# Will this change to a Trainium2 kernel pass its check?

The kernel runs 3 model parts in a row (qformer, siglip, santa) on the 8 cores of one Trainium2 chip. It is written with Tile and Bass and kept as a source tree under src/, which a build step joins into one file. The check builds it, runs it in the instruction-level simulator with the race detector on, and compares the outputs with a reference. The source before the change passes.

## The change

~~~diff
--- a/src/common/setup.py
+++ b/src/common/setup.py
@@ -20,15 +20,20 @@
         for view, source in qformer_load.first_vectors(k, k.stack):
             act.dma_start(out=view, in_=source).then_inc(k.setup_sem, 16)
         k.pid = sp.partition_id()
-        first, *others = qformer_load.own_vectors(k, p, k.stack, half)
-        for view, source in others:
-            sp.dma_start(out=view, in_=source).then_inc(k.setup_sem, 16)
+        parts = qformer_load.own_vectors(k, p, k.stack, half)
+        weights = qformer_load.own_weights(k, p)
+        for i, (t, view, source) in enumerate(weights):
+            if i == 2:
+                for v, x in parts:
+                    sp.dma_start(out=v, in_=x).then_inc(k.setup_sem, 16)
+            sp.dma_start(out=view, in_=source).then_inc(k.w_sems[i], 16)
+            s.counted(k.w_sems[i], 16, t)
         s.counted(k.setup_sem, 16 * len(k.stack.parts), k.stack.raw)
         c.fill(k, s)
         heads.zeros(k, s, p)
         s.pool.settle()
         s.pool.did(nc.gpsimd.memset(k.stack3.raw[:], 0.0))
-    return first
+        qformer_load.later_vectors(k, p, k.stack2)
 def more_vectors(k, name, queue, sem, stack, extra=()):
     parts = [*stack.parts, *[x for _, *xs in extra for x in xs]]
     with Section(k, name) as s:
--- a/src/common/vectors.py
+++ b/src/common/vectors.py
@@ -5,13 +5,16 @@
         self.rows, self.used, self.at, self.parts = rows, 0, {}, []
         self.raw = put(name + "_raw", [rows, 128], dtype)
         self.cols = put(name + "_cols", [128, rows], F32)
-    def add(self, name, src, rows, width=128, start=0, same_rows=False):
-        if not same_rows:
-            self.at[name] = (self.used, rows)
-            self.used += rows
-        r0 = self.at[name][0]
+    def add(self, name, src, rows, width=128, start=0, spread=None):
+        if name not in self.at:
+            n = 4 if spread else rows
+            self.at[name] = (self.used, n)
+            self.used += n
+        first, step = spread or (0, 1)
+        r0 = self.at[name][0] + first
         assert self.used <= self.rows, name
-        self.parts.append((self.raw[r0 : r0 + rows, start : start + width], src.rearrange("(r w) -> r w", w=width)))
+        out = self.raw[r0 : r0 + step * (rows - 1) + 1 : step, start : start + width]
+        self.parts.append((out, src.rearrange("(r w) -> r w", w=width)))
     def turn(self, k, s, bank):
         ps = k.arena.bank(bank, BF)[:, 0 : self.rows]
         a = s.pe.did(k.nc.tensor.transpose(ps, self.raw[:], k.consts.ident[0 : self.rows, 0 : self.rows]))
--- a/src/qformer/cross_attention.py
+++ b/src/qformer/cross_attention.py
@@ -3,12 +3,13 @@
 from src.qformer import heads
 from src.qformer.config import SCALE
 from src.qformer.plan import CROSS
+def queries(k, s, p):
+    ps = k.arena.bank(3)[:, 0:256]
+    a = s.pe.did(chain(k.nc, ps, [(p.w_cq[:, j, :], blocks_of(p.x_all[0], 32, j)) for j in range(6)]))
+    heads.queries(k, s, p, ps, a, "q_b_cq", 1)
 def run(k, s, p):
-    ps = k.arena.bank(5)[:, 0:256]
-    a = s.pe.did(chain(k.nc, ps, [(p.w_cq[:, j, :], blocks_of(p.x_all[0], 32, j)) for j in range(6)]))
-    marks = heads.queries(k, s, p, ps, a, "q_b_cq", 1)
     kT = p.kT[:].rearrange("p r c -> p (r c)")
-    units = [(p.qz[:, u, :], kT, marks[u]) for u in range(3)]
+    units = [(p.qz[:, u, :], kT, []) for u in range(3)]
     a = attend(k, s, units, 8, (heads.whole(lambda t: p.v[:, t, :]), []), SCALE, CROSS, k.attn.views(3, 8), heads.finish(k, s, p))
     s.hand(p.mix_give, a)
 
--- a/src/qformer/inputs.py
+++ b/src/qformer/inputs.py
@@ -8,9 +8,8 @@
     for g, (rows, tokens, slots) in enumerate(((96, slice(0, 12), slice(0, 8)), (80, slice(12, 32), slice(0, 4)), (80, slice(12, 32), slice(4, 8)))):
         ps, ins = turn_blocks(k, [p.x_nat[g][:, 128 * j : 128 * j + 128] for j in range(6)], g, rows)
         a = s.pe.did(ins)
-        line, copy = (s.act, nc.scalar.copy) if g == 1 else (s.dve, nc.vector.tensor_copy)
-        line.wait(a)
-        marks.append(line.did(copy(xT[:, :, slots, tokens], ps.rearrange("p j (c i) -> p j c i", c=slots.stop - slots.start))))
+        s.dve.wait(a)
+        marks.append(s.dve.did(nc.vector.tensor_copy(xT[:, :, slots, tokens], ps.rearrange("p j (c i) -> p j c i", c=slots.stop - slots.start))))
     return marks
 def turn_own(k, s, p, bank):
     ps, ins = turn_blocks(k, [p.x_own[:, 128 * j : 128 * j + 128] for j in range(6)], bank, 32)
--- a/src/qformer/layer.py
+++ b/src/qformer/layer.py
@@ -17,39 +17,57 @@
             line.wait(a)
         b = heads.mask_bias(k, s, p, "q_b_q", 0)
         s.act.wait(b)
-        self_attention.run(k, s, p, self_attention.project(k, s, p, marks), lambda s: memory.turn(k, s, p, a))
+        self_attention.run(k, s, p, self_attention.project(k, s, p, marks))
+        warm(k, 4)
     k.x.scatter("mix0", p.mix_got[0][:], p.mix_give[:])
 def first_out(k, p):
     with Section(k, "q_out0") as s:
-        k.norm.meet(s, p.r, p.x_give, p.xb)
+        k.norm.meet(s, p.r, p.x_give, p.xb, p.memT)
         s.pe.meet(p.w_o, 0, 1, 2)
         own = inputs.turn_own(k, s, p, 3)
+        a = memory.turn(k, s, p)
+        s.pe.wait(a)
         keys = lambda b, *tiles: memory.keys(k, s, p, b, tiles)
-        keys(0, 0, 1)
         ps, a = project(k, s, lambda c: p.w_o[:, c, :], lambda c: p.mix_got[0][:, c, :], 8, 6, 0)
         marks = []
         def rest(s):
+            marks.append(keys(0, 2, 3))
             memory.keys_out(k, s, p, 0, marks[-1])
-            memory.keys_out(k, s, p, 1, keys(1, 0, 1, 2, 3))
-        fill = [lambda s: keys(0, 2), lambda s: marks.append(keys(0, 3)), rest]
+            marks.append(keys(1, 0, 1, 2, 3))
+        fill = [lambda s: keys(0, 0), lambda s: keys(0, 1), rest]
         residual.close(k, s, p, ps, (a, own), ("q_g_a", "q_b_a", None), fill)
+        memory.keys_out(k, s, p, 1, marks[-1])
     k.x.gather("x0", p.x_all[0][:], p.x_give[:].rearrange("p j t -> p (j t)"))
     k.x.scatter("k", p.kT[:], p.k_give[:])
-def values(k, p):
-    with Section(k, "q_values") as s:
+def cross_queries(k, p):
+    with Section(k, "q_cross_q") as s:
+        s.pe.meet(p.w_cq, *MEMORY)
         a = k.stack2.turn(k, s, 4)
         s.dve.wait(a)
         s.dve.did(k.nc.vector.tensor_tensor(p.xb[:], p.xb[:], k.wide("q_b_co", 32), ALU.add))
         s.pool.wait(a)
-        heads.mask_bias(k, s, p, "q_b_cq", 1)
-        memory.values(k, s, p)
+        a = heads.mask_bias(k, s, p, "q_b_cq", 1)
+        s.act.wait(a)
+        memory.values(k, s, p, 0)
+        cross_attention.queries(k, s, p)
+        memory.values(k, s, p, 1)
     k.x.scatter("v", p.v[:], p.v_give[:])
 def cross_half(k, p):
     with Section(k, "q_cross") as s:
-        k.attn.meet(s, p.mix_give, p.qz)
-        s.pe.meet(p.w_cq, p.kT, *CROSS.banks())
+        k.attn.meet(s, p.mix_give)
+        s.pe.meet(p.kT, *CROSS.banks())
         cross_attention.run(k, s, p)
     k.x.scatter("mix1", p.mix_got[1][:], p.mix_give[:])
+def second_out(k, p):
+    with Section(k, "q_out1") as s:
+        k.norm.meet(s, p.r, p.x_give, p.xb)
+        s.pe.meet(p.w_co, 0, 1, 2)
+        warm(k, 8)
+        ps, a = project(k, s, lambda c: p.w_co[:, c, :], lambda c: p.mix_got[1][:, c, :], 8, 6, 0)
+        fill = [lambda s: warm(k, 2), lambda s: warm(k, 3), lambda s: warm(k, 14)]
+        residual.close(k, s, p, ps, (a,), ("q_g_c", "q_b_c", "q_b_down"), fill)
+        k.nc.scalar.preload_act_table_set("gelu_apprx_tanh_and_others")
+    k.x.gather("x1", p.x_all[1][:], p.x_give[:].rearrange("p j t -> p (j t)"))
 def ffn(k, p, beside):
     with Section(k, "q_ffn") as s:
         beside(s)
@@ -63,16 +81,6 @@
         k.stack3.turn(k, s, 6)
         warm(k, 12)
     k.x.scatter("y", p.y_got[:], p.y_give[:])
-def second_out(k, p):
-    with Section(k, "q_out1") as s:
-        k.norm.meet(s, p.r, p.x_give, p.xb)
-        s.pe.meet(p.w_co, 0, 1, 2)
-        warm(k, 8)
-        ps, a = project(k, s, lambda c: p.w_co[:, c, :], lambda c: p.mix_got[1][:, c, :], 8, 6, 0)
-        fill = [lambda s: warm(k, 2), lambda s: warm(k, 3), lambda s: warm(k, 14)]
-        residual.close(k, s, p, ps, (a,), ("q_g_c", "q_b_c", "q_b_down"), fill)
-        k.nc.scalar.preload_act_table_set("gelu_apprx_tanh_and_others")
-    k.x.gather("x1", p.x_all[1][:], p.x_give[:].rearrange("p j t -> p (j t)"))
 def close(k, s, p):
     k.norm.meet(s, p.r, p.y0T)
     s.pe.meet(*range(5))
--- a/src/qformer/load.py
+++ b/src/qformer/load.py
@@ -8,12 +8,15 @@
         stack.add("q_" + n, k.ins["qformer_" + n][:], 6)
     return list(stack.parts)
 def own_vectors(k, p, stack, half):
-    own = own_columns(k.pid)
-    n = len(stack.parts)
+    own, n = own_columns(k.pid), len(stack.parts)
     for name in ("b_k", "b_q"):
         stack.add("q_" + name, k.ins["qformer_" + name][own], 1)
     stack.add("mask", half[k.pid, :], 1)
-    return [(p.row_v[:], k.ins["qformer_b_v"][own].unsqueeze(0)), *stack.parts[n:]]
+    return stack.parts[n:]
+def own_weights(k, p):
+    own = own_columns(k.pid)
+    parts = [(t, t[:], blocks(k, n)[:, :, own]) for n, t in (("w_k", p.w_k), ("w_q", p.w_q), ("w_v", p.w_v))]
+    return [*parts, (p.row_v, p.row_v[:], k.ins["qformer_b_v"][own].unsqueeze(0))]
 def later_vectors(k, p, stack):
     i = k.ins
     stack.add("q_b_cq", i["qformer_b_cq"][own_columns(k.pid)], 1)
@@ -25,28 +28,23 @@
     st.load(p.rows, (p.rows[:, 0:768], row("b_ck")), (p.rows[:, 768:1536], row("b_cv")))
 def tokens(k, p):
     return [(t[:], k.ins["qformer_x"][lo:hi, :]) for t, (lo, hi) in zip(p.x_nat, ((0, 96), (96, 176), (176, 256)))]
-def first(k, p, st, row_v):
-    x, own = k.ins["qformer_x"], own_columns(k.pid)
-    for n, t in (("w_q", p.w_q), ("w_v", p.w_v)):
-        st.load(t, (t[:], blocks(k, n)[:, :, own]))
-    st.load(p.row_v, row_v)
+def first(k, p, st):
+    x = k.ins["qformer_x"]
+    st.load(p.x_own, (p.x_own[0:12, :], x[bass.ds(k.pid * 12, 12), :]), (p.x_own[12:32, :], x[bass.ds(k.pid * 20 + 96, 20), :]))
     st.load(p.mem_nat, (p.mem_nat[:], k.ins["qformer_mem"][:, :]))
-    st.load(p.x_own, (p.x_own[0:12, :], x[bass.ds(k.pid * 12, 12), :]), (p.x_own[12:32, :], x[bass.ds(k.pid * 20 + 96, 20), :]))
     memory_rows(k, p, st)
     out_weights(k, "w_o", p.w_o, st)
 def out_weights(k, name, t, st):
     src = k.ins["qformer_" + name].rearrange("(j r) c -> r j c", r=192)
     st.load(t, *[(t[:, e::2, :], src[64 * e : 64 * e + 128, :, :]) for e in range(2)])
-def keys(k, p, st):
-    for half, t in enumerate(p.w_ck):
-        st.load(t, (t[:], blocks(k, "w_ck")[:, :, 384 * half : 384 * half + 384]))
-    st.load(p.w_cq, (p.w_cq[:], blocks(k, "w_cq")[:, :, own_columns(k.pid)]))
-def values(k, p, st):
-    for half, t in enumerate(p.w_cv):
-        st.load(t, (t[:], blocks(k, "w_cv")[:, :, 384 * half : 384 * half + 384]))
+def memory(k, p, st):
+    for name, pair in (("w_ck", p.w_ck), ("w_cv", p.w_cv)):
+        for half, t in enumerate(pair):
+            st.load(t, (t[:], blocks(k, name)[:, :, 384 * half : 384 * half + 384]))
+        if name == "w_ck":
+            st.load(p.w_cq, (p.w_cq[:], blocks(k, "w_cq")[:, :, own_columns(k.pid)]))
 def late(k, p, st):
     out_weights(k, "w_co", p.w_co, st)
     st.load(p.w_up, (p.w_up[:], blocks(k, "w_up")))
-def down_weights(k, p, st):
     st.load(p.w_down, (p.w_down[:], blocks(k, "w_down")))
 
--- a/src/qformer/memory.py
+++ b/src/qformer/memory.py
@@ -3,13 +3,13 @@
 from src.qformer.plan import MEMORY
 def starts(c):
     return c // 2 * 192 + c % 2 * 64
-def turn(k, s, p, free):
-    s.pe.wait(free)
-    for bank, (lo, hi) in ((MEMORY[0], (0, 8)), (7, (8, 11))):
+def turn(k, s, p):
+    for bank, (lo, hi) in zip(MEMORY, ((0, 8), (8, 11))):
         ps, ins = turn_blocks(k, [p.mem_nat[:, 128 * j : 128 * j + 128] for j in range(lo, hi)], bank, 128)
         a = s.pe.did(ins)
-        s.act.wait(a)
-        s.act.did(k.nc.scalar.copy(p.memT[:, lo:hi, :], ps))
+        s.dve.wait(a)
+        a = s.dve.did(k.nc.vector.tensor_copy(p.memT[:, lo:hi, :], ps))
+    return a
 def keys(k, s, p, b, tiles):
     nc, ps = k.nc, k.arena.bank(MEMORY[b])
     for t in tiles:
@@ -23,15 +23,13 @@
     ps = k.arena.bank(MEMORY[b])
     a = s.act.did(k.nc.scalar.copy(p.k_give[:, 4 * b : 4 * b + 4, :], ps.rearrange("p (s r) -> p s r", r=128)))
     s.hand(MEMORY[b], a)
-def values(k, s, p):
+def values(k, s, p, b):
     nc = k.nc
-    for b, bank in enumerate(MEMORY):
-        ps = k.arena.bank(bank)[:, 0:384]
-        chain(nc, ps, [(p.memT[:, j, :], p.w_cv[b][:, j, :]) for j in range(11)], stop=False)
-        a = s.pe.did(nc.tensor.matmul(ps, lhsT=k.consts.ones[0:1, :], rhs=p.rows[:, 768 + 384 * b : 1152 + 384 * b], start=False, stop=True))
-        give = p.v_give[:].rearrange("p (j e) c -> p j e c", e=2)
-        line, copy = (s.dve, nc.vector.tensor_copy) if b else (s.act, nc.scalar.copy)
-        line.wait(a)
-        for e in range(2):
-            line.did(copy(give[:, 2 * b : 2 * b + 2, e, :], ps.rearrange("p (j c) -> p j c", c=192)[:, :, 64 * e : 64 * e + 128]))
+    ps = k.arena.bank(MEMORY[b])[:, 0:384]
+    chain(nc, ps, [(p.memT[:, j, :], p.w_cv[b][:, j, :]) for j in range(11)], stop=False)
+    a = s.pe.did(nc.tensor.matmul(ps, lhsT=k.consts.ones[0:1, :], rhs=p.rows[:, 768 + 384 * b : 1152 + 384 * b], start=False, stop=True))
+    give = p.v_give[:].rearrange("p (j e) c -> p j e c", e=2)
+    s.act.wait(a)
+    for e in range(2):
+        s.act.did(nc.scalar.copy(give[:, 2 * b : 2 * b + 2, e, :], ps.rearrange("p (j c) -> p j c", c=192)[:, :, 64 * e : 64 * e + 128]))
 
--- a/src/qformer/self_attention.py
+++ b/src/qformer/self_attention.py
@@ -24,12 +24,12 @@
             act.wait(m)
             made.append(act.did(nc.scalar.copy(p.v_self[:], vps)))
     return keys, units, values, made
-def run(k, s, p, work, last):
+def run(k, s, p, work):
     keys, units, values, made = work
     values(0)
     units = [(p.qz[:, u, :], p.kT_self[:], [keys, *units[u]]) for u in range(3)]
     groups = heads.whole(lambda t: p.v_self[:, t, :])
-    fill = [lambda s: None, lambda s: values(1), lambda s: None, lambda s: None, last]
+    fill = [lambda s: None, lambda s: values(1)]
     a = attend(k, s, units, 2, (groups, made), SCALE, SELF, k.attn.views(3, 2), heads.finish(k, s, p), fill)
     s.hand(p.mix_give, a)
 
--- a/src/santa/plan.py
+++ b/src/santa/plan.py
@@ -1,7 +1,7 @@
 from src.common.arena import BF, F32
 class Plan:
     def __init__(self, m):
-        p = m.santa.put
+        p = m.early.again().put
         self.w_k, self.w_v = p("t_w_k", [128, 16, 128], BF), p("t_w_v", [128, 16, 128], BF)
         self.w_q, self.w_o = p("t_w_q", [128, 16, 256], BF), p("t_w_o", [128, 16, 256], BF)
         p = m.kept.put
--- a/src/schedule.py
+++ b/src/schedule.py
@@ -28,7 +28,7 @@
         self.early = a.region("early", 42752)
         self.outs = a.region("outs", 24576)
         self.siglip = a.region("siglip", 29120)
-        self.santa = a.region("santa", 24576)
+        self.siglip_out = a.region("siglip_out", 20736)
         self.work = a.region("work", 62 * 1024)
         self.last = self.work.again(36 * 1024)
 class State:
@@ -46,6 +46,7 @@
         self.col, self.wide = columns.col, columns.wide
         self.stream, self.warm = Stream(self), Warm(put, BF)
         self.x_sems = [tc.alloc_semaphore(f"x{i}") for i in range(3)]
+        self.w_sems = [tc.alloc_semaphore(f"w{i}") for i in range(4)]
         self.y0_all = self.nc.dram_tensor("y0_all", [256, 768], BF)
         self.y1_all = self.nc.dram_tensor("y1_all", [256, 1152], BF)
         self.w_rest = self.nc.dram_tensor("w_rest", [128, 1152], BF)
@@ -69,42 +70,40 @@
     p, s, t = QformerPlan(m), SiglipPlan(m), SantaPlan(m)
     with tc.manual_schedule():
         k.x = Exchanges(k, NAMES, [*p.shared(), *s.shared(), *t.shared(), k.y0_all, k.y1_all])
-        row_v = setup(k, p)
-        st.load(p.w_k, (p.w_k[:], qformer_load.blocks(k, "w_k")[:, :, qformer_load.own_columns(k.pid)]))
-        qformer_load.first(k, p, st, row_v)
-        qformer_load.keys(k, p, st)
+        setup(k, p)
+        qformer_load.first(k, p, st)
+        qformer_load.memory(k, p, st)
         qformer.self_half(k, p)
-        more_vectors(k, "vectors2", k.nc.sync, k.vector_sems[0], k.stack2, qformer_load.later_vectors(k, p, k.stack2) or ())
-        qformer_load.values(k, p, st)
-        first_rows, last_rows = siglip_load.out_weights(k, s, st)
+        more_vectors(k, "vectors2", k.nc.sync, k.vector_sems[0], k.stack2)
+        siglip_load.out_rest(k, st)
         qformer.first_out(k, p)
-        qformer.values(k, p)
         st.after(p.x_all[0])
         qformer_load.late(k, p, st)
-        siglip_load.vectors(k, k.stack3)
-        more_vectors(k, "vectors3", k.nc.sync, k.vector_sems[1], k.stack3, santa_load.vectors(k, t, k.stack3))
-        siglip_load.out_rest(k, st)
+        qformer.cross_queries(k, p)
+        siglip_load.loads(k, s, st)
         qformer.cross_half(k, p)
         st.after(p.mix_got[1])
-        qformer_load.down_weights(k, p, st)
-        siglip_load.loads(k, s, st)
+        siglip_load.out_weights(k, s, st, slice(0, 4))
         qformer.second_out(k, p)
         st.after(p.x_all[1])
-        siglip_load.up_weights(k, s, st)
+        extra = [*siglip_load.vectors(k, k.stack3), *santa_load.vectors(k, t, k.stack3)]
+        more_vectors(k, "vectors3", k.nc.sync, k.vector_sems[1], k.stack3, extra)
         qformer.ffn(k, p, lambda sec: pack(k, sec, s))
         st.after(p.y_got)
-        first_rows()
+        siglip_load.out_weights(k, s, st, slice(4, 8))
+        siglip_load.up_weights(k, s, st)
         between(k, p, s)
         st.after(s.x_all[0])
-        last_rows()
         siglip_load.down_weights(k, s, st)
-        santa_load.cache(k, "k_past", t.k_nat, st)
+        for name, tensor in (("k_past", t.k_nat), ("v_past", t.v_nat)):
+            santa_load.cache(k, name, tensor, st)
         siglip.attention(k, s)
+        st.after(s.mix_got)
+        santa_load.loads(k, t, st, ("w_k", "w_v"))
         siglip.out(k, s)
         santa.turn_keys(k, t)
         st.after(s.x_all[1])
-        santa_load.cache(k, "v_past", t.v_nat, st)
-        santa_load.loads(k, t, st, ("w_k", "w_v", "w_q", "w_o"))
+        santa_load.loads(k, t, st, ("w_q", "w_o"))
         siglip.ffn(k, s)
         last(k, s, t)
         store(k, k.outs[0], k.y0_all)
--- a/src/siglip/attention.py
+++ b/src/siglip/attention.py
@@ -12,7 +12,7 @@
     for i, bank in enumerate((4, 5, 6, 3)):
         ps = k.arena.bank(bank)[0:108, 0:256]
         a = pe.did(chain(nc, ps, [(p.w_qkv[:, j, i, :], blocks_of(p.x_all[0], 32, j)) for j in range(9)]))
-        bias = k.col(f"s_pack{i}", parts=108)
+        bias = k.col("s_pack", i, parts=108)
         if i % 2:
             s.act.wait(a)
             marks.append(s.act.did(nc.scalar.activation(p.qk[:, i, :], ps, ACT.Identity, bias=bias)))
--- a/src/siglip/load.py
+++ b/src/siglip/load.py
@@ -13,21 +13,20 @@
     src = k.ins["siglip_w_o"].rearrange("(r h d) c -> h r d c", r=8, h=2)
     out = k.w_rest.rearrange("(h r e) c -> h r e c", h=2, r=8)
     st.load(k.w_rest, *[(out[h], src[h, :, 64:72, :]) for h in range(2)], run=1152)
-def out_weights(k, p, st):
-    src = k.ins["siglip_w_o"].rearrange("(r h d) c -> r h d c", r=8, h=2)
-    block = lambda t, i, r: (t[:, i, :], src[r, :, 0:64, :])
-    return lambda: st.load(p.w_o[0], *[block(p.w_o[0], i, i) for i in range(4)], run=1152), lambda: st.load(
-        p.w_o[1], *[block(p.w_o[1], i, 4 + i) for i in range(4)], (p.w_o[1][:, 4, :], k.w_rest[:, :]), reads=[k.w_rest], run=1152)
+def out_weights(k, p, st, cores):
+    src = k.ins["siglip_w_o"].rearrange("(r h d) c -> h d r c", r=8, h=2)
+    t = p.w_o[cores.start // 4]
+    parts = [(t[64 * h : 64 * h + 64, 0:4, :], src[h, 0:64, cores, :]) for h in range(2)]
+    rest = [(t[:, 4, :], k.w_rest[:, :])] if cores.stop == 8 else []
+    st.load(t, *parts, *rest, reads=[k.w_rest] if rest else ())
 def vectors(k, stack):
     i = k.ins
     for n in ("g_a", "b_a", "b_o", "g_m", "b_m", "b_down"):
         stack.add("s_" + n, i["siglip_" + n][:], 9)
-    for h in range(2):
-        for e, n in enumerate(("b_q", "b_k")):
-            name = f"s_pack{2 * h + e}"
-            at = 36 * (2 * h + e)
-            stack.add(name, i["siglip_" + n][72 * h : 72 * h + 72], 1, 72)
-            stack.add(name, i["siglip_b_v"][at : at + 36], 1, 36, start=72, same_rows=True)
+    stack.add("s_pack", i["siglip_b_q"][:], 2, 72, spread=(0, 2))
+    stack.add("s_pack", i["siglip_b_k"][:], 2, 72, spread=(1, 2))
+    stack.add("s_pack", i["siglip_b_v"][:], 4, 36, start=72, spread=(0, 1))
     stack.add("s_b_up", i["siglip_b_up"][0:512], 4)
     stack.add("s_b_up4", i["siglip_b_up"][512:538], 1, 26)
+    return ()
 
--- a/src/siglip/plan.py
+++ b/src/siglip/plan.py
@@ -7,9 +7,9 @@
         self.w_qkv = p("s_w_qkv", [128, 9, 4, 108], BF)
         self.w_up = p("s_w_up", [128, 9, 538], BF)
         self.w_down = p("s_w_down", [128, 5, 1152], BF)
-        p = m.santa.again().put
+        p = m.early.again(24576).put
         self.w_raw = [p(f"s_raw_{n}", [128, 9, 144], BF) for n in ("q", "k", "v")]
-        p = m.early.again().put
+        p = m.siglip_out.put
         self.w_o = [p("s_w_o0", [128, 4, 1152], BF), p("s_w_o1", [128, 5, 1152], BF)]
         p = m.kept.put
         self.y1T = p("s_y1T", [128, 9, 32], BF)
~~~

## Review

Which regions does src/schedule.py place where, and in which order do sections and loads run before the change, up to qformer.first_out?

~~~text
$ cat -n src/schedule.py | sed -n '1,80p'
1	from src.common.arena import BF, F32, Arena
2	from src.common.attend import Scratch
3	from src.common.consts import Consts
4	from src.common.exchange import Exchanges
5	from src.common.lines import Section
6	from src.common.norm import Norm
7	from src.common.rows_out import natural, store
8	from src.common.setup import more_vectors, setup
9	from src.common.stream import Stream
10	from src.common.warm import Warm
11	from src.common.vectors import Columns, Stack
12	from src.qformer import layer as qformer
13	from src.qformer import load as qformer_load
14	from src.qformer.plan import Plan as QformerPlan
15	from src.santa import layer as santa
16	from src.santa import load as santa_load
17	from src.santa import residual as santa_residual
18	from src.santa.plan import Plan as SantaPlan
19	from src.siglip import layer as siglip
20	from src.siglip import load as siglip_load
21	from src.siglip import residual as siglip_residual
22	from src.siglip.pack import pack
23	from src.siglip.plan import Plan as SiglipPlan
24	NAMES = ("k", "v", "mix0", "x0", "mix1", "x1", "y", "y0", "s_x0", "s_mix", "s_x1", "s_y", "y1", "t_res", "t_h", "t_q", "t_mix", "t_y")
25	class Memory:
26	    def __init__(self, a):
27	        self.kept = a.region("kept", 25 * 1024)
28	        self.early = a.region("early", 42752)
29	        self.outs = a.region("outs", 24576)
30	        self.siglip = a.region("siglip", 29120)
31	        self.santa = a.region("santa", 24576)
32	        self.work = a.region("work", 62 * 1024)
33	        self.last = self.work.again(36 * 1024)
34	class State:
35	    def __init__(self, tc, ins, outs):
36	        self.tc, self.nc, self.ins, self.outs = tc, tc.nc, ins, outs
37	        self.arena = Arena(self.nc)
38	        self.memory = m = Memory(self.arena)
39	        put = m.kept.put
40	        self.sems = {n: tc.alloc_semaphore("line_" + n) for n in ("pe", "act", "dve", "pool")}
41	        self.eye_sem, self.setup_sem, self.v_row_sem = (tc.alloc_semaphore(n) for n in ("eye", "setup", "v_row"))
42	        self.vector_sems = [tc.alloc_semaphore(f"vectors{i}") for i in range(2)]
43	        self.consts, self.norm, self.attn = Consts(self, put), Norm(put), Scratch(put)
44	        self.stack, self.stack2, self.stack3 = Stack(put, "stack", 21), Stack(put, "stack2", 40), Stack(put, "stack3", 100)
45	        columns = Columns(self.stack, self.stack2, self.stack3)
46	        self.col, self.wide = columns.col, columns.wide
47	        self.stream, self.warm = Stream(self), Warm(put, BF)
48	        self.x_sems = [tc.alloc_semaphore(f"x{i}") for i in range(3)]
49	        self.y0_all = self.nc.dram_tensor("y0_all", [256, 768], BF)
50	        self.y1_all = self.nc.dram_tensor("y1_all", [256, 1152], BF)
51	        self.w_rest = self.nc.dram_tensor("w_rest", [128, 1152], BF)
52	def between(k, p, s):
53	    with Section(k, "q_end") as sec:
54	        a = qformer.close(k, sec, p)
55	        siglip_residual.enter(k, sec, s, p.y0T, a)
56	    k.x.gather("s_x0", s.x_all[0][:], siglip.flat(s.x_give))
57	    natural(k, "y0_rows", p.y0T, p.y0, 6, (3,))
58	    k.x.gather_rows("y0", k.y0_all[:, :], p.y0[:])
59	def last(k, s, t):
60	    with Section(k, "s_end") as sec:
61	        santa_residual.enter(k, sec, t, s.y1T, siglip.close(k, sec, s))
62	    k.x.gather("t_h", t.h_all[:], siglip.flat(t.h_give))
63	    k.x.scatter("t_res", t.res_got[:], t.res_give[:].rearrange("p (s f) -> p s f", s=8))
64	    natural(k, "y1_rows", s.y1T, s.y1, 9, (4, 5))
65	    k.x.gather_rows("y1", k.y1_all[:, :], s.y1[:])
66	def run(tc, ins, outs):
67	    k = State(tc, ins, outs)
68	    m, st = k.memory, k.stream
69	    p, s, t = QformerPlan(m), SiglipPlan(m), SantaPlan(m)
70	    with tc.manual_schedule():
71	        k.x = Exchanges(k, NAMES, [*p.shared(), *s.shared(), *t.shared(), k.y0_all, k.y1_all])
72	        row_v = setup(k, p)
73	        st.load(p.w_k, (p.w_k[:], qformer_load.blocks(k, "w_k")[:, :, qformer_load.own_columns(k.pid)]))
74	        qformer_load.first(k, p, st, row_v)
75	        qformer_load.keys(k, p, st)
76	        qformer.self_half(k, p)
77	        more_vectors(k, "vectors2", k.nc.sync, k.vector_sems[0], k.stack2, qformer_load.later_vectors(k, p, k.stack2) or ())
78	        qformer_load.values(k, p, st)
79	        first_rows, last_rows = siglip_load.out_weights(k, s, st)
80	        qformer.first_out(k, p)
~~~

How do region and again in src/common/arena.py place their tiles, and what do they assert?

~~~text
$ cat -n src/common/arena.py | sed -n '1,39p'
1	from concourse import mybir
2	BF = mybir.dt.bfloat16
3	F32 = mybir.dt.float32
4	SIZE = {BF: 2, F32: 4}
5	SLAB = 206 * 1024
6	class Arena:
7	    def __init__(self, nc):
8	        self.nc = nc
9	        self.base = (nc.sbuf_base + 31) // 32 * 32
10	        self.slab = nc.alloc_sbuf_tensor("slab", [128, SLAB], mybir.dt.uint8)
11	        self.top = 0
12	        self.psum = [nc.alloc_psum_tensor(f"bank{i}", [128, 512], F32) for i in range(8)]
13	        self.tensors = {t.name: t for t in self.psum}
14	    def at(self, name, shape, dtype, offset):
15	        n = SIZE[dtype]
16	        for s in shape[1:]:
17	            n *= s
18	        end = offset + (n + 31) // 32 * 32
19	        assert end <= SLAB, f"{name} ends at {end}, past the slab"
20	        t = self.nc.alloc_sbuf_tensor_at(name, list(shape), dtype, offset=self.base + offset)
21	        self.tensors[t.name] = t
22	        return t, end
23	    def region(self, name, size):
24	        r = Region(self, name, self.top, size)
25	        self.top += size
26	        assert self.top <= SLAB, f"{name} ends at {self.top}"
27	        return r
28	    def bank(self, i, dtype=F32):
29	        ap = self.psum[i][:]
30	        return ap if dtype == F32 else ap.bitcast(dtype)
31	class Region:
32	    def __init__(self, arena, name, start, size):
33	        self.arena, self.name, self.start, self.size, self.top = arena, name, start, size, start
34	    def put(self, name, shape, dtype):
35	        t, self.top = self.arena.at(name, shape, dtype, self.top)
36	        assert self.top <= self.start + self.size, f"{name} ends at {self.top - self.start} of {self.size} in {self.name}"
37	        return t
38	    def again(self, offset=0):
39	        return Region(self.arena, self.name, self.start + offset, self.size - offset)
~~~

The region method asserts that the sum stays within SLAB of 210944 bytes, and again restarts a region at an offset, so santa and siglip tiles in early overlay qformer tiles. How do Section, hand, meet and counted order the engines in src/common/lines.py?

~~~text
$ cat -n src/common/lines.py | sed -n '1,47p'
1	import re
2	class Line:
3	    def __init__(self, engine, sem, psum):
4	        self.engine, self.sem, self.psum, self.n = engine, sem, psum, 0
5	    def did(self, ins):
6	        ins.then_inc(self.sem, 1)
7	        self.n += 1
8	        return self, self.n
9	    def wait(self, *marks):
10	        for line, n in marks:
11	            self.engine.wait_ge(line.sem, n)
12	    def meet(self, *tensors):
13	        tensors = [self.psum[t] if isinstance(t, int) else t for t in tensors]
14	        self.engine.clobber_nop([self.engine.lower_ap(t[:]) for t in tensors])
15	    def settle(self):
16	        if self.n:
17	            self.engine.wait_ge(self.sem, self.n)
18	class Section:
19	    def __init__(self, k, name):
20	        self.k, self.name, self.done, self.handed = k, name, {}, set()
21	        nc, psum = k.nc, k.arena.psum
22	        engines = {"pe": nc.tensor, "act": nc.scalar, "dve": nc.vector, "pool": nc.gpsimd}
23	        self.pe, self.act, self.dve, self.pool = (Line(e, k.sems[n], psum) for n, e in engines.items())
24	        self.lines = self.pe, self.act, self.dve, self.pool
25	    def hand(self, tensor, *marks):
26	        tensor = self.k.arena.psum[tensor] if isinstance(tensor, int) else tensor
27	        for line, n in marks:
28	            self.done.setdefault((line.sem, n), []).append(tensor[:])
29	        self.handed.add(tensor.name)
30	    def counted(self, sem, total, *tensors):
31	        self.done[(sem, total)] = [t[:] for t in tensors]
32	        self.handed.update(t.name for t in tensors)
33	    def __enter__(self):
34	        self.guard = self.k.tc.tile_critical(name=self.name, done=self.done)
35	        self.guard.__enter__()
36	        return self
37	    def __exit__(self, kind, value, trace):
38	        if kind is None:
39	            tensors = self.k.arena.tensors
40	            for line in self.lines:
41	                if not line.n:
42	                    continue
43	                body = " ".join(str(i) for i in self.k.nc.cur_bb.bb.instructions if str(i.engine) == str(line.engine.engine))
44	                named = dict.fromkeys(re.findall(r"sym_ap\(([^)]*)\)", body))
45	                rest = [tensors[n][:] for n in named if n in tensors and n not in self.handed]
46	                self.done.setdefault((line.sem, line.n), []).extend(rest)
47	        return self.guard.__exit__(kind, value, trace)
~~~

Region.put asserts the bounds of each region. Which semaphores does src/common/setup.py raise?

~~~text
$ cat -n src/common/setup.py | sed -n '1,37p'
1	from src.common.lines import Section
2	from src.qformer import heads
3	from src.qformer import load as qformer_load
4	def setup(k, p):
5	    nc, c, act, sp = k.nc, k.consts, k.nc.scalar, k.nc.sync
6	    eye, half = c.tables(nc)
7	    with Section(k, "tokens") as s:
8	        act.dma_start(out=c.id32[:], in_=eye[:, :]).then_inc(k.eye_sem, 16)
9	        for t, sem, (view, source) in zip(p.x_nat, k.x_sems, qformer_load.tokens(k, p)):
10	            act.dma_start(out=view, in_=source).then_inc(sem, 16)
11	            s.counted(sem, 16, t)
12	        a = s.dve.did(nc.vector.memset(c.ones[:], 1.0))
13	        b = s.dve.did(nc.vector.memset(k.warm.source[:], 1.0))
14	        s.hand(c.ones, a)
15	        s.hand(k.warm.source, b)
16	        nc.vector.wait_ge(k.eye_sem, 16)
17	        s.dve.did(nc.vector.tensor_copy(c.ident[:], c.id32[:]))
18	    act.preload_act_table_set("natural_log_exp_and_others")
19	    with Section(k, "setup") as s:
20	        for view, source in qformer_load.first_vectors(k, k.stack):
21	            act.dma_start(out=view, in_=source).then_inc(k.setup_sem, 16)
22	        k.pid = sp.partition_id()
23	        first, *others = qformer_load.own_vectors(k, p, k.stack, half)
24	        for view, source in others:
25	            sp.dma_start(out=view, in_=source).then_inc(k.setup_sem, 16)
26	        s.counted(k.setup_sem, 16 * len(k.stack.parts), k.stack.raw)
27	        c.fill(k, s)
28	        heads.zeros(k, s, p)
29	        s.pool.settle()
30	        s.pool.did(nc.gpsimd.memset(k.stack3.raw[:], 0.0))
31	    return first
32	def more_vectors(k, name, queue, sem, stack, extra=()):
33	    parts = [*stack.parts, *[x for _, *xs in extra for x in xs]]
34	    with Section(k, name) as s:
35	        for view, source in parts:
36	            queue.dma_start(out=view, in_=source).then_inc(sem, 16)
37	        s.counted(sem, 16 * len(parts), stack.raw, *[t for t, *_ in extra])
~~~

The change moves loads of santa and siglip tiles. What does st.load wait for in src/common/stream.py, and what does st.after order?

~~~text
$ cat -n src/common/stream.py | sed -n '1,23p'
1	SLOTS = 8
2	RUN = 768
3	def chunks(n, run=RUN):
4	    parts = -(-n // run)
5	    cuts = [n * i // parts for i in range(parts + 1)]
6	    return [slice(a, b) for a, b in zip(cuts, cuts[1:])]
7	class Stream:
8	    def __init__(self, k):
9	        self.k, self.turn, self.gate = k, 0, None
10	        self.ring = [k.tc.alloc_semaphore(f"ring{i}") for i in range(SLOTS)]
11	    def load(self, tensor, *parts, reads=(), run=RUN):
12	        sem, nc = self.ring[self.turn % SLOTS], self.k.nc
13	        self.turn += 1
14	        gate, self.gate = self.gate, None
15	        tensors = [t[:] for t in (tensor, gate, *reads) if t is not None]
16	        pieces = [(v[..., c], x[..., c]) for v, x in parts for c in chunks(v.shape[-1], run)]
17	        with self.k.tc.tile_critical(name=f"load{self.turn}", done={(sem, 16 * len(pieces)): tensors}):
18	            if gate is not None:
19	                nc.sync.keepalive_nop([nc.sync.lower_ap(gate[:])])
20	            for view, source in pieces:
21	                nc.sync.dma_start(out=view, in_=source).then_inc(sem, 16)
22	    def after(self, buffer):
23	        self.gate = buffer
~~~

The change puts santa and siglip tiles into the early region. Which qformer tiles lie in which region and in which order?

~~~text
$ cat -n src/qformer/plan.py | sed -n '1,42p'
1	from src.common.arena import BF, F32
2	from src.common.attend import Rings
3	SELF = Rings(rows=(0, 1), shifted=(2, 3), sums=(5,), outputs=(4,))
4	CROSS = Rings(rows=(0, 1), shifted=(2, 3), sums=(5,), outputs=(4, 6))
5	MEMORY = (6, 5)
6	class Plan:
7	    def __init__(self, m):
8	        p = m.early.put
9	        self.x_nat = [p("x_nat0", [96, 768], BF), p("x_nat1", [80, 768], BF), p("x_nat2", [80, 768], BF)]
10	        self.x_own = p("x_own", [32, 768], BF)
11	        self.mem_nat = p("mem_nat", [128, 1408], BF)
12	        self.w_ck, self.w_cv = ([p(f"{n}{half}", [128, 11, 384], BF) for half in (0, 1)] for n in ("w_ck", "w_cv"))
13	        p = m.outs.put
14	        self.w_o, self.w_co = (p(n, [128, 8, 768], BF) for n in ("w_o", "w_co"))
15	        p = m.kept.put
16	        self.y0T = p("y0T", [128, 6, 32], BF)
17	        self.y0 = p("y0", [32, 768], BF)
18	        p = m.work.put
19	        self.w_q, self.w_k, self.w_v, self.w_cq = (p(n, [128, 6, 128], BF) for n in ("w_q", "w_k", "w_v", "w_cq"))
20	        self.w_up = p("w_up", [128, 6, 384], BF)
21	        self.w_down = p("w_down", [128, 3, 768], BF)
22	        self.xT = p("xT", [128, 6, 256], BF)
23	        self.memT = p("memT", [128, 11, 128], BF)
24	        self.row_v, self.rows = p("q_row_v", [1, 128], BF), p("q_rows", [1, 768 * 2], BF)
25	        self.masked_bias = p("masked_bias", [128, 2], F32)
26	        self.qz = p("qz", [128, 3, 128], BF)
27	        self.kT = p("kT", [128, 8, 128], BF)
28	        self.v = p("v", [128, 8, 128], BF)
29	        self.kT_self = p("kT_self", [128, 256], BF)
30	        self.v_self = p("v_self", [128, 2, 128], BF)
31	        self.k_give, self.v_give = p("k_give", [128, 8, 128], BF), p("v_give", [128, 8, 128], BF)
32	        self.mix_give = p("mix_give", [128, 8, 32], BF)
33	        self.mix_got = [p(f"mix_got{n}", [128, 8, 32], BF) for n in (0, 1)]
34	        self.xb = p("xb", [128, 6, 32], F32)
35	        self.r = p("r", [128, 6, 32], F32)
36	        self.x_give = p("x_give", [128, 6, 32], BF)
37	        self.x_all = [p(f"x_all{n}", [128, 8, 6 * 32], BF) for n in (0, 1)]
38	        self.hid = p("hid", [128, 3, 256], BF)
39	        self.y_give = p("y_give", [128, 8, 6 * 32], BF)
40	        self.y_got = p("y_got", [128, 8, 6 * 32], BF)
41	    def shared(self):
42	        return [self.kT, self.v, *self.mix_got, *self.x_all, self.y_got]
~~~

What does src/qformer/layer.py do in each section before the change, and what does it meet?

~~~text
$ cat -n src/qformer/layer.py | sed -n '1,80p'
1	from concourse import mybir
2	from src.common.ffn import down, up
3	from src.common.lines import Section
4	from src.common.matmul import blocks_of, fold
5	from src.common.out_proj import project
6	from src.common.warm import warm
7	from src.qformer import cross_attention, heads, inputs, memory, residual, self_attention
8	from src.qformer.plan import CROSS, MEMORY, SELF
9	ALU = mybir.AluOpType
10	BLOCKS = (128, 128, 128)
11	def self_half(k, p):
12	    with Section(k, "q_self") as s:
13	        warm(k, 5)
14	        marks = inputs.turn_x(k, s, p)
15	        a = k.stack.turn(k, s, 6)
16	        for line in (s.act, s.dve, s.pool):
17	            line.wait(a)
18	        b = heads.mask_bias(k, s, p, "q_b_q", 0)
19	        s.act.wait(b)
20	        self_attention.run(k, s, p, self_attention.project(k, s, p, marks), lambda s: memory.turn(k, s, p, a))
21	    k.x.scatter("mix0", p.mix_got[0][:], p.mix_give[:])
22	def first_out(k, p):
23	    with Section(k, "q_out0") as s:
24	        k.norm.meet(s, p.r, p.x_give, p.xb)
25	        s.pe.meet(p.w_o, 0, 1, 2)
26	        own = inputs.turn_own(k, s, p, 3)
27	        keys = lambda b, *tiles: memory.keys(k, s, p, b, tiles)
28	        keys(0, 0, 1)
29	        ps, a = project(k, s, lambda c: p.w_o[:, c, :], lambda c: p.mix_got[0][:, c, :], 8, 6, 0)
30	        marks = []
31	        def rest(s):
32	            memory.keys_out(k, s, p, 0, marks[-1])
33	            memory.keys_out(k, s, p, 1, keys(1, 0, 1, 2, 3))
34	        fill = [lambda s: keys(0, 2), lambda s: marks.append(keys(0, 3)), rest]
35	        residual.close(k, s, p, ps, (a, own), ("q_g_a", "q_b_a", None), fill)
36	    k.x.gather("x0", p.x_all[0][:], p.x_give[:].rearrange("p j t -> p (j t)"))
37	    k.x.scatter("k", p.kT[:], p.k_give[:])
38	def values(k, p):
39	    with Section(k, "q_values") as s:
40	        a = k.stack2.turn(k, s, 4)
41	        s.dve.wait(a)
42	        s.dve.did(k.nc.vector.tensor_tensor(p.xb[:], p.xb[:], k.wide("q_b_co", 32), ALU.add))
43	        s.pool.wait(a)
44	        heads.mask_bias(k, s, p, "q_b_cq", 1)
45	        memory.values(k, s, p)
46	    k.x.scatter("v", p.v[:], p.v_give[:])
47	def cross_half(k, p):
48	    with Section(k, "q_cross") as s:
49	        k.attn.meet(s, p.mix_give, p.qz)
50	        s.pe.meet(p.w_cq, p.kT, *CROSS.banks())
51	        cross_attention.run(k, s, p)
52	    k.x.scatter("mix1", p.mix_got[1][:], p.mix_give[:])
53	def ffn(k, p, beside):
54	    with Section(k, "q_ffn") as s:
55	        beside(s)
56	        s.pe.meet(p.w_up, p.w_down, *range(7))
57	        s.act.meet(p.hid, p.y_give)
58	        s.dve.meet(p.y_give)
59	        marks = up(k, s, p.w_up, lambda j: blocks_of(p.x_all[1], 32, j), 6, BLOCKS, lambda m: k.col("q_b_up", m), p.hid, (0, 1, 2))
60	        marks = down(k, s, p.w_down, p.hid, marks, 6, BLOCKS, p.y_give, (3, 4, 5))
61	        s.hand(p.y_give, *marks)
62	        k.nc.scalar.preload_act_table_set("natural_log_exp_and_others")
63	        k.stack3.turn(k, s, 6)
64	        warm(k, 12)
65	    k.x.scatter("y", p.y_got[:], p.y_give[:])
66	def second_out(k, p):
67	    with Section(k, "q_out1") as s:
68	        k.norm.meet(s, p.r, p.x_give, p.xb)
69	        s.pe.meet(p.w_co, 0, 1, 2)
70	        warm(k, 8)
71	        ps, a = project(k, s, lambda c: p.w_co[:, c, :], lambda c: p.mix_got[1][:, c, :], 8, 6, 0)
72	        fill = [lambda s: warm(k, 2), lambda s: warm(k, 3), lambda s: warm(k, 14)]
73	        residual.close(k, s, p, ps, (a,), ("q_g_c", "q_b_c", "q_b_down"), fill)
74	        k.nc.scalar.preload_act_table_set("gelu_apprx_tanh_and_others")
75	    k.x.gather("x1", p.x_all[1][:], p.x_give[:].rearrange("p j t -> p (j t)"))
76	def close(k, s, p):
77	    k.norm.meet(s, p.r, p.y0T)
78	    s.pe.meet(*range(5))
79	    ps = k.arena.bank(0)[:, 0:192]
80	    a = s.pe.did(fold(k.nc, k.consts.ident, ps, p.y_got))
~~~

Lines.py showed one mark per engine that did work, carrying the tensors its instructions name that are not handed; stream.py showed eight ring semaphores and SyncE as the load queue. The early region holds x_nat, x_own, mem_nat, w_ck and w_cv. Which engines run heads.queries, mask_bias and zeros in src/qformer/heads.py?

~~~text
$ cat -n src/qformer/heads.py | sed -n '1,35p'
1	from concourse import mybir
2	ALU = mybir.AluOpType
3	ACT = mybir.ActivationFunctionType
4	def queries(k, s, p, ps, ready, name, which):
5	    nc, act, dve, col, m = k.nc, s.act, s.dve, k.col, k.col("mask")
6	    low, up = slice(0, 64), slice(64, 128)
7	    dve.wait(ready)
8	    a = dve.did(nc.vector.tensor_scalar(p.qz[low, 0, :], ps[low, 0:128], col(name, parts=64), None, ALU.add))
9	    act.wait(ready)
10	    b = act.did(nc.scalar.activation(p.qz[up, 1, :], ps[up, 128:256], ACT.Identity, bias=col(name, parts=64, start=64)))
11	    c = dve.did(nc.vector.tensor_scalar(p.qz[low, 2, :], ps[low, 128:256], col(name, parts=64), m[low, :], ALU.add, ALU.mult))
12	    bias = p.masked_bias[up, which : which + 1]
13	    d = act.did(nc.scalar.activation(p.qz[up, 2, :], ps[up, 0:128], ACT.Identity, bias=bias, scale=m[up, :]))
14	    return [a], [b], [c, d]
15	def zeros(k, s, p):
16	    for rows, u in ((slice(64, 128), 0), (slice(0, 64), 1)):
17	        s.pool.settle()
18	        s.pool.did(k.nc.gpsimd.memset(p.qz[rows, u, :], 0.0))
19	def mask_bias(k, s, p, name, which):
20	    s.pool.settle()
21	    return s.pool.did(k.nc.gpsimd.tensor_tensor(p.masked_bias[:, which : which + 1], k.col(name), k.col("mask"), ALU.mult))
22	def whole(value):
23	    return lambda u: [(slice(0, 128), slice(0, 128), value)]
24	def finish(k, s, p):
25	    nc, dve, m = k.nc, s.dve, k.col("mask")
26	    g = p.mix_give[:].rearrange("p s t -> p (s t)")
27	    def run(u, o, r, marks):
28	        dve.wait(*marks)
29	        if u < 2:
30	            rows = slice(64 * u, 64 * u + 64)
31	            return dve.did(nc.vector.tensor_tensor(g[rows, 128 * u : 128 * u + 128], o[rows, 0:128], r[rows, :], ALU.mult))
32	        for rows, cols in ((slice(0, 64), slice(128, 256)), (slice(64, 128), slice(0, 128))):
33	            a = dve.did(nc.vector.scalar_tensor_tensor(g[rows, cols], o[rows, 0:128], m[rows, :], r[rows, :], ALU.mult, ALU.mult))
34	        return a
35	    return run
~~~

The bodies of the sections q_self to q_out1 in src/qformer/layer.py were shown; the listing stops inside close. Which banks and waits does the keys and values code in src/qformer/memory.py use before the change?

~~~text
$ cat -n src/qformer/memory.py | sed -n '1,36p'
1	from src.common.matmul import chain
2	from src.common.turn import turn_blocks
3	from src.qformer.plan import MEMORY
4	def starts(c):
5	    return c // 2 * 192 + c % 2 * 64
6	def turn(k, s, p, free):
7	    s.pe.wait(free)
8	    for bank, (lo, hi) in ((MEMORY[0], (0, 8)), (7, (8, 11))):
9	        ps, ins = turn_blocks(k, [p.mem_nat[:, 128 * j : 128 * j + 128] for j in range(lo, hi)], bank, 128)
10	        a = s.pe.did(ins)
11	        s.act.wait(a)
12	        s.act.did(k.nc.scalar.copy(p.memT[:, lo:hi, :], ps))
13	def keys(k, s, p, b, tiles):
14	    nc, ps = k.nc, k.arena.bank(MEMORY[b])
15	    for t in tiles:
16	        at, here = starts(4 * b + t), ps[:, 128 * t : 128 * t + 128]
17	        w, col = p.w_ck[at // 384], at % 384
18	        chain(nc, here, [(w[:, j, col : col + 128], p.memT[:, j, :]) for j in range(11)], stop=False)
19	        ins = nc.tensor.matmul(here, lhsT=p.rows[:, at : 128 + at], rhs=k.consts.ones[0:1, :], start=False, stop=True)
20	    return s.pe.did(ins)
21	def keys_out(k, s, p, b, ready):
22	    s.act.wait(ready)
23	    ps = k.arena.bank(MEMORY[b])
24	    a = s.act.did(k.nc.scalar.copy(p.k_give[:, 4 * b : 4 * b + 4, :], ps.rearrange("p (s r) -> p s r", r=128)))
25	    s.hand(MEMORY[b], a)
26	def values(k, s, p):
27	    nc = k.nc
28	    for b, bank in enumerate(MEMORY):
29	        ps = k.arena.bank(bank)[:, 0:384]
30	        chain(nc, ps, [(p.memT[:, j, :], p.w_cv[b][:, j, :]) for j in range(11)], stop=False)
31	        a = s.pe.did(nc.tensor.matmul(ps, lhsT=k.consts.ones[0:1, :], rhs=p.rows[:, 768 + 384 * b : 1152 + 384 * b], start=False, stop=True))
32	        give = p.v_give[:].rearrange("p (j e) c -> p j e c", e=2)
33	        line, copy = (s.dve, nc.vector.tensor_copy) if b else (s.act, nc.scalar.copy)
34	        line.wait(a)
35	        for e in range(2):
36	            line.did(copy(give[:, 2 * b : 2 * b + 2, e, :], ps.rearrange("p (j c) -> p j c", c=192)[:, :, 64 * e : 64 * e + 128]))
~~~

Meet is built on clobber_nop and the sections on tile_critical. Which pages of docs explain how tile_critical places the waits of other tiles, and how the done marks are used?

~~~text
$ grep -rnE 'tile_critical|clobber_nop|keepalive_nop' docs
(library or docs, not printed)
~~~

The grep over docs pointed to lines 118 to 180 of docs/trainium-docs/programming-models/02-tile.md. Where does a section with done= wait?

~~~text
$ cat -n docs/trainium-docs/programming-models/02-tile.md | sed -n '112,184p'
(library or docs, not printed)
~~~

The Tile page says that tensors which alloc_sbuf_tensor_at placed on shared bytes under different names count as aliases, and that Tile orders accesses to them at the edges of a section with done=. The order inside the body and true listed counts stay with the kernel. The trailing warm matmuls of q_self come after the last PE mark. Which bank does warm use, who else meets tiles, and where is xb written?

~~~text
$ grep -rnE 'BANK =|BANKS|meet\(|p\.xb|s_pack|bank\([0-9]|\(7, |7\)' src
src/common/norm.py:10:    def meet(self, s, *more):
src/common/norm.py:11:        s.dve.meet(self.near, self.cen, self.sq, *more)
src/common/norm.py:12:        s.act.meet(self.rstd)
src/common/norm.py:13:        s.pool.meet(self.out)
src/common/warm.py:1:BANK = 7
src/common/lines.py:12:    def meet(self, *tensors):
src/common/attend.py:91:    def meet(self, s, *more):
src/common/attend.py:92:        s.dve.meet(self.diag, self.maxes, self.recip, *more)
src/common/attend.py:93:        s.act.meet(self.pT)
src/qformer/self_attention.py:11:    kps, qps = a.bank(3)[:, 0:256], a.bank(4)[:, 0:256]
src/qformer/self_attention.py:12:    vps = a.bank(5)[:, 0:256].rearrange("p (t c) -> p t c", c=128)
src/qformer/layer.py:24:        k.norm.meet(s, p.r, p.x_give, p.xb)
src/qformer/layer.py:25:        s.pe.meet(p.w_o, 0, 1, 2)
src/qformer/layer.py:42:        s.dve.did(k.nc.vector.tensor_tensor(p.xb[:], p.xb[:], k.wide("q_b_co", 32), ALU.add))
src/qformer/layer.py:49:        k.attn.meet(s, p.mix_give, p.qz)
src/qformer/layer.py:50:        s.pe.meet(p.w_cq, p.kT, *CROSS.banks())
src/qformer/layer.py:56:        s.pe.meet(p.w_up, p.w_down, *range(7))
src/qformer/layer.py:57:        s.act.meet(p.hid, p.y_give)
src/qformer/layer.py:58:        s.dve.meet(p.y_give)
src/qformer/layer.py:68:        k.norm.meet(s, p.r, p.x_give, p.xb)
src/qformer/layer.py:69:        s.pe.meet(p.w_co, 0, 1, 2)
src/qformer/layer.py:77:    k.norm.meet(s, p.r, p.y0T)
src/qformer/layer.py:78:    s.pe.meet(*range(5))
src/qformer/layer.py:79:    ps = k.arena.bank(0)[:, 0:192]
src/qformer/inputs.py:19:    return s.dve.did(k.nc.vector.tensor_tensor(p.xb[:], ps, k.wide("q_b_o", 32), ALU.add))
src/qformer/memory.py:8:    for bank, (lo, hi) in ((MEMORY[0], (0, 8)), (7, (8, 11))):
src/qformer/cross_attention.py:7:    ps = k.arena.bank(5)[:, 0:256]
src/qformer/residual.py:7:    out, mark = layer_norm(k, s, total(k, ps, p.xb, p.r), ready, 6, 0, 32, 1e-5, lambda lo, hi: wide(gain, 32, lo, hi), 1, fill)
src/qformer/residual.py:13:    dve.did(nc.vector.tensor_tensor(p.xb[:], out, wide(bias, 32), ALU.add))
src/qformer/residual.py:16:        dve.did(nc.vector.tensor_tensor(p.xb[:], p.xb[:], wide(following, 32), ALU.add))
src/santa/layer.py:13:        s.pe.meet(p.w_q, 4, 5)
src/santa/layer.py:14:        s.dve.meet(p.q_give)
src/santa/layer.py:15:        s.act.meet(p.q_give)
src/santa/layer.py:19:        s.dve.meet(k.attn.maxes, k.attn.recip, p.diag, p.mix_give)
src/santa/layer.py:20:        s.act.meet(p.pT)
src/santa/layer.py:21:        s.pe.meet(p.kT, *range(7))
src/santa/layer.py:27:        s.dve.meet(p.y)
src/santa/layer.py:28:        ps = k.arena.bank(0)[0:96, 0:256]
src/santa/projections.py:7:    ps = k.arena.bank(2)[:, 0:12]
src/santa/projections.py:11:    ps = k.arena.bank(3)[0:12, 0:128]
(62 lines in all)
~~~

The grep showed BANK = 7 for warm, no other meet of qz, and xb written on DVE at inputs.py:19, residual.py:13 and 16 and layer.py:42. The exactness of the overlap test for the stepped s_pack rows, the semaphore limit and the readers of bank 7 in siglip and santa stayed unread. Does the changed kernel pass the check with these points open?

## Verdict

1. Memory: early holds 42752 bytes; the santa weights take 0 to 24576 and w_raw 24576 to 32352, over w_ck1 and w_cv0. Their loads come after q_cross_q in the trace, and Tile orders aliases at section edges. s_w_o fills the 20736 bytes of siglip_out. The regions sum to 206272 of 210944.
2. Mem transposition: the act copies and bank 7 give way to DVE copies from banks 6 and 5. PE waits for the last DVE mark before keys rewrites either bank. ACT hands each bank after the keys mark.
3. Cross queries: the empty marks remove the waits in the body, but qz is now written in an earlier section and is not handed, so its DVE and ACT marks cover it (lines.py:46). Bank 3 replaces bank 5. ACT waits for mask_bias, and heads.queries keeps DVE and ACT on different partition halves.
4. Setup: four w_sems each get one increment of 16 and one counted tile; setup_sem counts the same list as its DMAs.
5. Trailing warm in q_self follows the last PE mark but writes bank 7; later access by another engine was not fully read. q_ffn does the like, which closes nothing.
6. s_pack rows 0, 2 and 1, 3 match index 2h+e. The stepped partition DMA and the exactness of the overlap test stay open, as does the semaphore limit. They are weighed as unlikely to fail.
7. Gates wait for earlier exchanges in the trace, so no cycle is seen.

Forecast: passes.

## The check

~~~text
tile_stack_qformer_siglip_santa.py: 42 modules, 1379 lines
Relative error of output 0 in the simulator: 3.465e-03
Relative error of output 1 in the simulator: 4.517e-03
Relative error of output 2 in the simulator: 5.242e-03
1 passed
~~~

## What the pass rests on

The check passed with relative errors up to 5.242e-03. The wait of ACT for the mask bias in q_cross_q is the candidate. Which lines of the changed src/qformer/layer.py hold it, and what stands beside it?

~~~text
$ cat -n src/qformer/layer.py | sed -n '22,62p'
22	    k.x.scatter("mix0", p.mix_got[0][:], p.mix_give[:])
23	def first_out(k, p):
24	    with Section(k, "q_out0") as s:
25	        k.norm.meet(s, p.r, p.x_give, p.xb, p.memT)
26	        s.pe.meet(p.w_o, 0, 1, 2)
27	        own = inputs.turn_own(k, s, p, 3)
28	        a = memory.turn(k, s, p)
29	        s.pe.wait(a)
30	        keys = lambda b, *tiles: memory.keys(k, s, p, b, tiles)
31	        ps, a = project(k, s, lambda c: p.w_o[:, c, :], lambda c: p.mix_got[0][:, c, :], 8, 6, 0)
32	        marks = []
33	        def rest(s):
34	            marks.append(keys(0, 2, 3))
35	            memory.keys_out(k, s, p, 0, marks[-1])
36	            marks.append(keys(1, 0, 1, 2, 3))
37	        fill = [lambda s: keys(0, 0), lambda s: keys(0, 1), rest]
38	        residual.close(k, s, p, ps, (a, own), ("q_g_a", "q_b_a", None), fill)
39	        memory.keys_out(k, s, p, 1, marks[-1])
40	    k.x.gather("x0", p.x_all[0][:], p.x_give[:].rearrange("p j t -> p (j t)"))
41	    k.x.scatter("k", p.kT[:], p.k_give[:])
42	def cross_queries(k, p):
43	    with Section(k, "q_cross_q") as s:
44	        s.pe.meet(p.w_cq, *MEMORY)
45	        a = k.stack2.turn(k, s, 4)
46	        s.dve.wait(a)
47	        s.dve.did(k.nc.vector.tensor_tensor(p.xb[:], p.xb[:], k.wide("q_b_co", 32), ALU.add))
48	        s.pool.wait(a)
49	        a = heads.mask_bias(k, s, p, "q_b_cq", 1)
50	        s.act.wait(a)
51	        memory.values(k, s, p, 0)
52	        cross_attention.queries(k, s, p)
53	        memory.values(k, s, p, 1)
54	    k.x.scatter("v", p.v[:], p.v_give[:])
55	def cross_half(k, p):
56	    with Section(k, "q_cross") as s:
57	        k.attn.meet(s, p.mix_give)
58	        s.pe.meet(p.kT, *CROSS.banks())
59	        cross_attention.run(k, s, p)
60	    k.x.scatter("mix1", p.mix_got[1][:], p.mix_give[:])
61	def second_out(k, p):
62	    with Section(k, "q_out1") as s:
~~~

Lines 49 and 50 of src/qformer/layer.py hold the mask bias and the wait of ACT for it; values and queries below read on ACT. Does the race detector report the reads of ACT in heads.queries once line 50 is gone?

In q_cross_q GpSimd writes column 1 of masked_bias, after DVE has written the columns of stack2. ACT reads both as biases in heads.queries, now in the same section, where Tile adds no wait between instructions of the body. Line 50 of src/qformer/layer.py makes ACT wait for the GpSimd mark, which itself follows the DVE mark. Without it, the body's own waits hold ACT behind PE marks alone, and PE waits in the body's own code for neither engine. The race detector should report the reads of ACT as unordered with these writes, even if the values are in place by then.

~~~diff
--- a/src/qformer/layer.py
+++ b/src/qformer/layer.py
@@ -47,7 +47,6 @@
         s.dve.did(k.nc.vector.tensor_tensor(p.xb[:], p.xb[:], k.wide("q_b_co", 32), ALU.add))
         s.pool.wait(a)
         a = heads.mask_bias(k, s, p, "q_b_cq", 1)
-        s.act.wait(a)
         memory.values(k, s, p, 0)
         cross_attention.queries(k, s, p)
         memory.values(k, s, p, 1)
~~~

Data race: the race detector should raise RaceCondition between the ACT activation of heads.queries in q_cross_q and the DVE write of the stack2 columns or the GpSimd write of masked_bias.

~~~text
tile_stack_qformer_siglip_santa.py: 42 modules, 1378 lines
E   concourse.bass_interp.WorkerRaceCondition: Worker process crashed during simulation: 4 (exit code 1), 7 (exit code 1)
E   Worker 4 raised bass_rust.RaceCondition: Single-core race (core 3)
E   READ(timed_kernel/stack2_cols_110) without proper synchronization with prior op WRITE(timed_kernel/stack2_cols_110) which is DVE instruction #30, but this READ is only synchronized with DVE instructions through #29.
E   Prior Instruction I-723 : DVE TensorCopy wait:S[line_dve]>=29 out=[dt.float32@timed_kernel/stack2_cols_110_set:[[40, 128], [1, 40]]] in=[dt.bfloat16@bank4_set:[[1024, 128], [1, 40]]]  update:S[line_dve]++1 layer=timed_kernel
E   Current Instruction I-752 : ACT Activation wait:S[DMAHOSTGEN1_88]>=16 out=[dt.bfloat16@timed_kernel/qz_138_set+24704:[[384, 64], [1, 128]]] in=[dt.float32@bank3_set+32896:[[512, 64], [1, 128]], dt.float32@timed_kernel/stack2_cols_110_set+2560:[[40, 64], [1, 1]], 1, 0] func=ActivationFunctionType.Identity  update:S[line_act]++1 layer=timed_kernel
E   Prior WRITE AP: PhysicalAccessPattern(ap=[[40, 128], [1, 40]], offset=0, dtype=dt.float32, dynamic_ap_info=None, memref='timed_kernel/stack2_cols_110', memsetref='timed_kernel/stack2_cols_110_set', shape_register=None, bass_ap=None)
E   Current READ AP: PhysicalAccessPattern(ap=[[40, 64], [1, 1]], offset=2560, dtype=dt.float32, dynamic_ap_info=None, memref='timed_kernel/stack2_cols_110', memsetref='timed_kernel/stack2_cols_110_set', shape_register=None, bass_ap=None)
E   Shadow view of prior WRITE:475
E   Shadow view of current READ:518
E   Prior Instruction Traceback:
E     File "test_sim_stack_qformer_siglip_santa.py", line 1161, in test_tile_stack_qformer_siglip_santa
E       _rtest()
E     File "test_sim_stack_qformer_siglip_santa.py", line 867, in test_tile_stack_qformer_siglip_santa
E       _ret = tile_stack_qformer_siglip_santa_kernel(tc, ins, outs)
E     File "src/main.py:13, in tile_stack_qformer_siglip_santa_kernel
E       schedule__run(tc, ins, outs)
E     File "src/schedule.py:82, in schedule__run
E       qformer_layer__cross_queries(k, p)
E     File "src/qformer/layer.py:45, in qformer_layer__cross_queries
E       a = k.stack2.turn(k, s, 4)
E     File "src/common/vectors.py:22, in turn
E       return s.dve.did(k.nc.vector.tensor_copy(self.cols[:], ps))
E   Current Instruction Traceback:
E     File "test_sim_stack_qformer_siglip_santa.py", line 1161, in test_tile_stack_qformer_siglip_santa
E       _rtest()
E     File "test_sim_stack_qformer_siglip_santa.py", line 867, in test_tile_stack_qformer_siglip_santa
E       _ret = tile_stack_qformer_siglip_santa_kernel(tc, ins, outs)
E     File "src/main.py:13, in tile_stack_qformer_siglip_santa_kernel
E       schedule__run(tc, ins, outs)
E     File "src/schedule.py:82, in schedule__run
E       qformer_layer__cross_queries(k, p)
E     File "src/qformer/layer.py:51, in qformer_layer__cross_queries
E       qformer_cross_attention__queries(k, s, p)
E     File "src/qformer/cross_attention.py:9, in qformer_cross_attention__queries
E       qformer_heads__queries(k, s, p, ps, a, "q_b_cq", 1)
E     File "src/qformer/heads.py:10, in qformer_heads__queries
E       b = act.did(nc.scalar.activation(p.qz[up, 1, :], ps[up, 128:256], qformer_heads__ACT.Identity, bias=col(name, parts=64, start=64)))
E   caused by RuntimeError: in instruction I-752: OpDebugInfo(OpDebugInfoData { op_name: None, tensorizer_id: None, filename: Some("tile_stack_qformer_siglip_santa.py"), lineno: Some(348), bass_funcname: Some("qformer_heads__queries"), kernel_name: Some("test_tile_stack_qformer_siglip_santa:timed_kernel"), 
E   (The other workers' errors are in this exception's `raised`, and on stderr.)
1 failed
~~~

## Why

The change moves heads.queries from q_cross into q_cross_q, where DVE writes the stack2 columns and GpSimd then writes masked_bias. ACT reads both, and s.act.wait(a) at line 50 of src/qformer/layer.py orders it behind the GpSimd mark, which follows the DVE mark. The changed kernel passed; without that line, worker 4 raised RaceCondition: the ACT activation at heads.py line 10 read stack2_cols unordered with the DVE copy at vectors.py line 22. The message does not name masked_bias, and the runs do not isolate the moved tiles, the w_sems or the stepped s_pack rows. In these versions, the ACT read of the stack2 columns in heads.queries held with its writer in an earlier section, or in the same section with a wait in the body, and raced in the same section without that wait.

Read before the verdict: src/schedule.py:1-80, src/common/arena.py:1-39, src/common/lines.py:1-47, src/common/setup.py:1-37, src/common/stream.py:1-23, src/qformer/plan.py:1-42, src/qformer/layer.py:1-80, src/qformer/heads.py:1-35, src/qformer/memory.py:1-36, docs/trainium-docs/programming-models/02-tile.md:112-184.
